# Will this change to a Trainium2 kernel pass its check?

The kernel runs 3 model parts in a row (vith, minicpm2, bitnet) on the 8 cores of one Trainium2 chip. It is written with Tile and Bass and kept as a source tree under src/, which a build step joins into one file. The check builds it, runs it in the instruction-level simulator with the race detector on, and compares the outputs with a reference. The source before the change passes.

## The change

~~~diff
--- a/src/bitnet/cache.py
+++ b/src/bitnet/cache.py
@@ -5,8 +5,7 @@
 def load_keys(k, stream):
     tile = k.buf("b_kn")
     src = k.ins["bitnet_k_past"].rearrange("b h s e -> (b h s) e").rearrange("(g p i) e -> p g i e", p=P, i=RUN)
-    half = PAIRS // RUN // 2
-    stream.fill(tile, [(tile[:, s, :, :], src[:, s, :, :]) for s in (slice(0, half), slice(half, PAIRS // RUN))])
+    stream.fill(tile, [(tile[:], src)])
 def load_values(k, stream):
     tile = k.buf("b_vn")
     src = k.ins["bitnet_v_past"].rearrange("b h (c i) e -> i c (b h) e", i=RUN)
--- a/src/bitnet/plan.py
+++ b/src/bitnet/plan.py
@@ -7,12 +7,12 @@
 SHARDS |= {f"bitnet_{n}": (ALL, None, None, None) for n in ("k_past", "v_past")}
 VECTORS = [("bitnet_g_a", c.TILES, P)]
 LOADS = [
-    Load("b_wqkv", "bitnet_w_q", pieces=2, cols=(0, Q_OWN)),
+    Load("b_wqkv", "bitnet_w_q", cols=(0, Q_OWN)),
     Load("b_wqkv", "bitnet_w_k", cols=(Q_OWN, Q_OWN + KV_OWN)),
     Load("b_wqkv", "bitnet_w_v", cols=(Q_OWN + KV_OWN, Q_OWN + 2 * KV_OWN)),
-    Load("b_wo", "bitnet_w_o", pieces=2),
-    Load("b_wg", "bitnet_w_gate", "(p k) n -> p k n", pieces=2),
-    Load("b_wu", "bitnet_w_up", "(p k) n -> p k n", pieces=2),
+    Load("b_wo", "bitnet_w_o"),
+    Load("b_wg", "bitnet_w_gate", "(p k) n -> p k n"),
+    Load("b_wu", "bitnet_w_up", "(p k) n -> p k n"),
 ]
 def plan(a):
     a.buf("b_kn", (P, PAIRS // 4, 4, c.HD), BF16, "v_attn", "v_ffnA")
--- a/src/common/stream.py
+++ b/src/common/stream.py
@@ -1,25 +1,30 @@
 from dataclasses import dataclass
-from src.common.dims import P
+from src.common.dims import P, size
 from src.common.order import wait_for
-RING = 6
+RING = 4
+PIECE = 256 * 1024
 @dataclass
 class Load:
     buf: str
     src: str
     layout: str = "(k p) n -> p k n"
     p: int = P
-    pieces: int = 1
     cols: tuple = ()
 class Stream:
     def __init__(self, k):
         self.k, self.n = k, 0
         self.sems = [k.tc.alloc_semaphore(f"stream{i}") for i in range(RING)]
     def fill(self, tile, copies, after=None):
-        sem = self.sems[self.n % RING]
-        self.n += 1
-        with self.k.tc.tile_critical(name=f"load{self.n}", done={(sem, 16 * len(copies)): [tile[:]]}) as section:
-            for dst, src in copies:
-                self.k.nc.sync.dma_start(out=dst, in_=src).then_inc(sem, 16)
+        sync, self.n = self.k.nc.sync, self.n + 1
+        pieces = [p for dst, src in copies for p in split(dst, src)]
+        turns = [len(range(j, len(pieces), RING)) for j in range(RING)]
+        done = {(self.sems[j], 16 * n): [tile[:]] for j, n in enumerate(turns) if n}
+        with self.k.tc.tile_critical(name=f"load{self.n}", done=done) as section:
+            for i, (dst, src) in enumerate(pieces):
+                sem, turn = self.sems[i % RING], i // RING
+                if turn:
+                    sync.wait_ge(sem, 16 * turn)
+                sync.dma_start(out=dst, in_=src).then_inc(sem, 16)
         if after is not None:
             wait_for(self.k, section, after, "this load must not compete with the exchange before")
     def issue(self, loads, gate=False):
@@ -28,12 +33,16 @@
             tile, copies = self.k.buf(buf), []
             for load in (x for x in loads if x.buf == buf):
                 src = self.k.ins[load.src].rearrange(load.layout, p=load.p)
-                n = src.shape[1]
                 a, b = load.cols or (0, src.shape[2])
-                for i in range(load.pieces):
-                    lo, hi = n * i // load.pieces, n * (i + 1) // load.pieces
-                    copies.append((tile[: load.p, lo:hi, a:b], src[:, lo:hi, :]))
+                copies.append((tile[: load.p, :, a:b], src))
             self.fill(tile, copies, after)
+def split(dst, src):
+    total = size(dst.dtype)
+    for d in dst.shape:
+        total *= d
+    k, n = dst.shape[1], -(-total // PIECE)
+    step = max(1, k // n)
+    return [(dst[:, i : min(i + step, k)], src[:, i : min(i + step, k)]) for i in range(0, k, step)]
 def burst(k, name, tile, copies, engine):
     sem = k.tc.alloc_semaphore(name)
     with k.tc.tile_critical(name=name, done={(sem, 16 * len(copies)): [tile[:]]}):
--- a/src/minicpm2/plan.py
+++ b/src/minicpm2/plan.py
@@ -11,10 +11,10 @@
     Load("m_wqkv", "minicpm2_w_q", cols=(0, Q)),
     Load("m_wqkv", "minicpm2_w_k", cols=(Q, Q + K)),
     Load("m_wqkv", "minicpm2_w_v", cols=(Q + K, Q + 2 * K)),
-    Load("m_wo", "minicpm2_w_o", "(p k) n -> p k n", pieces=6),
-    Load("m_wg", "minicpm2_w_gate", pieces=2),
-    Load("m_wu", "minicpm2_w_up", pieces=2),
-    Load("m_wdown", "minicpm2_w_down", p=c.FF_P, pieces=2),
+    Load("m_wo", "minicpm2_w_o", "(p k) n -> p k n"),
+    Load("m_wg", "minicpm2_w_gate"),
+    Load("m_wu", "minicpm2_w_up"),
+    Load("m_wdown", "minicpm2_w_down", p=c.FF_P),
 ]
 PHASES = {"A": ("v_ffnB", "m_qkvA", "m_qkvB", "m_ffnA", "m_ffnB"), "B": ("m_qkvA", "m_qkvB", "m_ffnA", "m_ffnB", "b_qkv")}
 def plan(a):
--- a/src/vith/plan.py
+++ b/src/vith/plan.py
@@ -21,9 +21,9 @@
     Load("v_wv", "vith_w_v", "(p k) n -> p k n"),
 ]
 LOADS = [
-    Load("v_wo", "vith_w_o", "(p k) n -> p k n", pieces=5),
-    Load("v_wup", "vith_w_up", pieces=2),
-    Load("v_wdown", "vith_w_down", pieces=2),
+    Load("v_wo", "vith_w_o", "(p k) n -> p k n"),
+    Load("v_wup", "vith_w_up"),
+    Load("v_wdown", "vith_w_down"),
 ]
 def plan(a):
     a.buf("v_x", (P, CHUNKS, c.D), BF16, "start", "v_qkv")
~~~

## Review

Nothing has been printed yet beyond the change itself, which replaces one semaphore per load by four shared ones with waits between pieces. This read opens the old src/common/stream.py: how does the old code pick a semaphore, what done counts does it state, and what does wait_for receive as its section?

~~~text
$ cat -n src/common/stream.py | sed -n '1,60p'
1	from dataclasses import dataclass
2	from src.common.dims import P
3	from src.common.order import wait_for
4	RING = 6
5	@dataclass
6	class Load:
7	    buf: str
8	    src: str
9	    layout: str = "(k p) n -> p k n"
10	    p: int = P
11	    pieces: int = 1
12	    cols: tuple = ()
13	class Stream:
14	    def __init__(self, k):
15	        self.k, self.n = k, 0
16	        self.sems = [k.tc.alloc_semaphore(f"stream{i}") for i in range(RING)]
17	    def fill(self, tile, copies, after=None):
18	        sem = self.sems[self.n % RING]
19	        self.n += 1
20	        with self.k.tc.tile_critical(name=f"load{self.n}", done={(sem, 16 * len(copies)): [tile[:]]}) as section:
21	            for dst, src in copies:
22	                self.k.nc.sync.dma_start(out=dst, in_=src).then_inc(sem, 16)
23	        if after is not None:
24	            wait_for(self.k, section, after, "this load must not compete with the exchange before")
25	    def issue(self, loads, gate=False):
26	        after = self.k.latest if gate else None
27	        for buf in dict.fromkeys(load.buf for load in loads):
28	            tile, copies = self.k.buf(buf), []
29	            for load in (x for x in loads if x.buf == buf):
30	                src = self.k.ins[load.src].rearrange(load.layout, p=load.p)
31	                n = src.shape[1]
32	                a, b = load.cols or (0, src.shape[2])
33	                for i in range(load.pieces):
34	                    lo, hi = n * i // load.pieces, n * (i + 1) // load.pieces
35	                    copies.append((tile[: load.p, lo:hi, a:b], src[:, lo:hi, :]))
36	            self.fill(tile, copies, after)
37	def burst(k, name, tile, copies, engine):
38	    sem = k.tc.alloc_semaphore(name)
39	    with k.tc.tile_critical(name=name, done={(sem, 16 * len(copies)): [tile[:]]}):
40	        for dst, src in copies:
41	            engine.dma_start(out=dst, in_=src).then_inc(sem, 16)
~~~

The old fill uses one semaphore per load, in turn over six (lines 4, 18), states done as 16 times the number of copies (line 20), and hands wait_for the section (line 24). The new one waits inside the section at 16 times turn, counted from zero. What do the library and docs say of tile_critical, its done counts, and clears between sections?

~~~text
$ grep -rnE 'tile_critical|[Cc]ritical.*(done|clear|semaphore)|def alloc_semaphore' lib/concourse
(library or docs, not printed)
~~~

The search named tile_rust.pyi, with alloc_semaphore at line 734 and tile_critical at line 849; clears between sections were not in those lines. This read opens tile_critical from line 845 on: what counts may done state, who clears the semaphores, and may two sections share a semaphore or wait inside the body?

~~~text
$ cat -n lib/concourse/tile_rust.pyi | sed -n '845,922p'
(library or docs, not printed)
~~~

The stub gives only the signature of tile_critical, with done as a map from semaphore and count to tensors; who clears, and whether sections may share a semaphore, is not in those lines. What do the docs say on done= and on semaphores used again by a later section?

~~~text
$ grep -rnE 'done=|tile_critical|alloc_semaphore' docs
(library or docs, not printed)
~~~

The grep pointed to docs/trainium-docs/programming-models/02-tile.md, where line 147 says that several sections may use one semaphore, as the counts in done start anew on entering each section, and line 173 speaks of resets. This read opens lines 116 to 178: do wait_ge values in the body also count from the entry, and what must the rules of a shared semaphore meet?

~~~text
$ cat -n docs/trainium-docs/programming-models/02-tile.md | sed -n '116,178p'
(library or docs, not printed)
~~~

The doc (02-tile.md lines 157 and 161) says of a semaphore listed in done that its count at entry is added to the body's own wait_ge and that an increment waits for the previous section's full count; the build stops if Tile can tell by counting that a body's increments miss the largest listed value. Open hazards: a caller whose shapes break split, a leftover pieces field, an order cycle on the sync engine through shared semaphores, a gated load. Where are fill, size, pieces, sync and wait_for used?

~~~text
$ grep -rnE '\.fill\(|stream\.|Stream|pieces|RING|def size|\.sync\b|wait_for|\.latest|\.issue\(|load_keys|load_values|burst\(' src
src/minicpm2/rope.py:7:    burst(k, "rope_rows", rows, [(rows[:, i, :, :], k.ins[n].rearrange("(t p) f -> p t f", p=P)) for i, n in enumerate(names)], k.nc.sync)
src/minicpm2/plan.py:14:    Load("m_wo", "minicpm2_w_o", "(p k) n -> p k n", pieces=6),
src/minicpm2/plan.py:15:    Load("m_wg", "minicpm2_w_gate", pieces=2),
src/minicpm2/plan.py:16:    Load("m_wu", "minicpm2_w_up", pieces=2),
src/minicpm2/plan.py:17:    Load("m_wdown", "minicpm2_w_down", p=c.FF_P, pieces=2),
src/minicpm2/ffn.py:13:            k.latest = accumulate(nc, acc[:, i, :], [(k.buf(w)[:, m, cols], by_owner(h, m)) for m in range(c.TILES)])
src/minicpm2/qkv.py:12:        k.latest = accumulate(nc, acc[:, i, :], [(w[:, m, i * P : (i + 1) * P], in_order(hg, m, g)) for m in range(c.TILES)])
src/schedule.py:13:from src.common.stream import Stream
src/schedule.py:39:    stream = Stream(k)
src/schedule.py:50:    stream.issue(v_plan.QKV_LOADS)
src/schedule.py:63:    stream.issue(v_plan.LOADS)
src/schedule.py:72:    b_cache.load_keys(k, stream)
src/schedule.py:73:    stream.issue(m_plan.LOADS[:4])
src/schedule.py:82:    loads = [(2 + i, call(stream.issue, [load], True), 0) for i, load in enumerate(m_plan.LOADS[4:])]
src/schedule.py:87:    run(weave(qkv, (1, call(stream.issue, b_plan.LOADS[:3], True), 0)))
src/schedule.py:90:    run(weave(m_qkv.heads(k, B), (1, call(b_cache.load_values, k, stream), 0)))
src/schedule.py:94:    ffn = [(2, m_out_proj.project(k, B), 0), *spread(second, 3), (9, call(stream.issue, b_plan.LOADS[3:4], True), 0)]
src/schedule.py:95:    ffn += [(10, call(v_handover.store, k), 0), (11, call(stream.issue, b_plan.LOADS[4:5], True), 0)]
src/schedule.py:103:    stream.issue(b_plan.LOADS[5:], True)
src/common/down.py:10:            k.latest = accumulate(k.nc, acc[:, m, :], [(w[: cfg.FF_P, f, cols], hid[: cfg.FF_P, f, :]) for f in range(cfg.FF_TILES)])
src/common/dims.py:13:def size(dtype):
src/common/banks.py:3:RINGS = {
src/common/banks.py:10:assert sum(RINGS.values()) == 8
src/common/banks.py:15:            for name, n in RINGS.items()
src/common/stream.py:3:from src.common.order import wait_for
src/common/stream.py:4:RING = 6
src/common/stream.py:11:    pieces: int = 1
src/common/stream.py:13:class Stream:
src/common/stream.py:16:        self.sems = [k.tc.alloc_semaphore(f"stream{i}") for i in range(RING)]
src/common/stream.py:18:        sem = self.sems[self.n % RING]
src/common/stream.py:22:                self.k.nc.sync.dma_start(out=dst, in_=src).then_inc(sem, 16)
src/common/stream.py:24:            wait_for(self.k, section, after, "this load must not compete with the exchange before")
src/common/stream.py:26:        after = self.k.latest if gate else None
src/common/stream.py:33:                for i in range(load.pieces):
src/common/stream.py:34:                    lo, hi = n * i // load.pieces, n * (i + 1) // load.pieces
src/common/stream.py:36:            self.fill(tile, copies, after)
src/common/stream.py:37:def burst(k, name, tile, copies, engine):
src/common/order.py:2:def wait_for(k, later, earlier, reason):
src/common/vectors.py:20:    burst(k, "vectors", rows, copies, k.nc.sync)
src/common/kernel.py:8:        self.latest = None
(60 lines in all)
~~~

In the printed lines, stream.py line 36 calls fill, inside issue, and src/schedule.py (lines 50 to 103) calls issue and the cache loaders; the pieces= arguments printed lie in minicpm2, but 20 of 60 lines were cut, and size is at dims.py line 13. This read opens src/schedule.py: in which order do the loads run, what are they gated on, and what else shares the sync engine?

~~~text
$ cat -n src/schedule.py | sed -n '30,109p'
30	from src.vith import qkv as v_qkv
31	from src.vith.config import C as V
32	PHASES = [
33	    "start", "v_qkv", "v_attn", "v_out", "v_ffnA", "v_ffnB",
34	    "m_qkvA", "m_qkvB", "m_ffnA", "m_ffnA2", "m_ffnB", "b_qkv", "b_attn", "b_out", "b_ffn", "end",
35	]
36	DRAM = {"y0": (V.T, V.D), "y1": (M.T, M.D), "y2": (N.T, N.D)}
37	SENDS = 25
38	def program(k, stack):
39	    stream = Stream(k)
40	    vith_start(k, stream)
41	    k.wire = Wire(k, stack, SENDS, DRAM)
42	    keys = vith_middle(k, stream)
43	    vith_to_minicpm2(k, stream, keys)
44	    minicpm2_to_bitnet(k, stream)
45	    bitnet(k, stream)
46	def vith_start(k, stream):
47	    pid = k.nc.gpsimd.partition_id()
48	    v_norm_in.load(k)
49	    v_norm_in.load_gains(k)
50	    stream.issue(v_plan.QKV_LOADS)
51	    v_norm_in.load_bias(k)
52	    vectors.load(k)
53	    consts.make(k)
54	    v_norm_in.normalize(k, 0)
55	    v_norm_in.normalize_on_act(k, 1)
56	    v_norm_in.load_own_rows(k, pid)
57	    v_norm_in.prepare(k)
58	    v_norm_in.turn(k, A)
59	    v_norm_in.normalize(k, 2)
60	    vectors.turn(k)
61	    v_qkv.prepare(k)
62	    v_norm_in.normalize(k, 3)
63	    stream.issue(v_plan.LOADS)
64	    m_rope.load(k)
65	    b_rope.load(k)
66	    b_out_proj.load_gain(k)
67	    run(v_qkv.run(k, A))
68	    v_norm_in.turn(k, B)
69	    small = chain(*(call(v_norm_in.turn_own_rows, k, g) for g in (A, B)), m_rope.make(k), call(b_rope.make, k))
70	    run(weave(v_qkv.run(k, B), *spread(small, 2)))
71	def vith_middle(k, stream):
72	    b_cache.load_keys(k, stream)
73	    stream.issue(m_plan.LOADS[:4])
74	    run(v_attention.run(k))
75	    keys = b_cache.turn_keys(k)
76	    run(v_out_proj.project(k, A))
77	    run(weave(v_out_proj.normalize(k, A), *spread(keys, 1, times=3)))
78	    run(v_out_proj.project(k, B))
79	    run(weave(v_out_proj.normalize(k, B), *spread(keys, 1, times=3)))
80	    return keys
81	def vith_to_minicpm2(k, stream, keys):
82	    loads = [(2 + i, call(stream.issue, [load], True), 0) for i, load in enumerate(m_plan.LOADS[4:])]
83	    run(weave(v_ffn.run(k, A), *spread(keys, 1, times=9), *loads))
84	    first = chain(call(v_handover.finish, k, A), m_norm_in.run(k, A))
85	    run(weave(v_ffn.run(k, B), *spread(first, 5)))
86	    qkv = chain(m_qkv.heads(k, A), call(v_handover.finish, k, B))
87	    run(weave(qkv, (1, call(stream.issue, b_plan.LOADS[:3], True), 0)))
88	    run(weave(m_attention.run(k, A), *spread(m_norm_in.run(k, B), 1), (3, v_handover.rows(k, A), 0)))
89	def minicpm2_to_bitnet(k, stream):
90	    run(weave(m_qkv.heads(k, B), (1, call(b_cache.load_values, k, stream), 0)))
91	    run(m_out_proj.project(k, A))
92	    run(weave(m_attention.run(k, B), *spread(m_out_proj.normalize(k, A), 1), (6, v_handover.rows(k, B), 0)))
93	    second = m_out_proj.normalize(k, B)
94	    ffn = [(2, m_out_proj.project(k, B), 0), *spread(second, 3), (9, call(stream.issue, b_plan.LOADS[3:4], True), 0)]
95	    ffn += [(10, call(v_handover.store, k), 0), (11, call(stream.issue, b_plan.LOADS[4:5], True), 0)]
96	    run(weave(m_ffn.run(k, A), *ffn))
97	    first = chain(call(m_handover.finish, k, A), b_norm_in.run(k))
98	    ffn = [*spread(first, 5, times=4), (8, m_handover.turn_rows(k, A), 0), (9, call(b_norm_in.send_rows, k), 0)]
99	    ffn += [(10, chain(call(b_norm_in.in_order, k), call(b_qkv.run, k), call(b_qkv.send, k)), 0)]
100	    run(weave(m_ffn.run(k, B), *ffn))
101	def bitnet(k, stream):
102	    m_handover.send_rows(k, A)
103	    stream.issue(b_plan.LOADS[5:], True)
104	    b_attention.run(k)
105	    b_attention.send(k)
106	    m_handover.finish(k, B)
107	    run(m_handover.turn_rows(k, B))
108	    b_out_proj.project(k)
109	    b_out_proj.send(k)
~~~

The printed loads are traced in one program order, with gates from line 82 on, and vith_start issues the QKV loads at line 50 and the rest at 63. Of other work on sync, the search before showed the bursts in minicpm2/rope.py line 7 and common/vectors.py line 20. This looks up the rest: which lines name sync, which call fill, and what shape and lifetime does each loaded buffer have?

~~~text
$ grep -rnE 'nc\.sync|stream\.fill|pieces=[0-9]+, cols|v_.*pieces|a\.buf\("([vmb]_w[a-z]+|b_[kv]n)"|a\.buf\((f|name|n|w|buf)|Engine.*SP|for .*a\.buf' src
src/minicpm2/rope.py:7:    burst(k, "rope_rows", rows, [(rows[:, i, :, :], k.ins[n].rearrange("(t p) f -> p t f", p=P)) for i, n in enumerate(names)], k.nc.sync)
src/minicpm2/plan.py:25:    a.buf("m_wqkv", (P, c.TILES, Q + 2 * K), BF16, "v_attn", "m_qkvB")
src/minicpm2/plan.py:26:    a.buf("m_wo", (P, c.TILES, c.D), BF16, "v_attn", "m_ffnA")
src/minicpm2/plan.py:27:    a.buf("m_wg", (P, c.TILES, c.FF_TILES * c.FF_P), BF16, "v_ffnA", "m_ffnB")
src/minicpm2/plan.py:28:    a.buf("m_wu", (P, c.TILES, c.FF_TILES * c.FF_P), BF16, "v_ffnA", "m_ffnB")
src/minicpm2/plan.py:29:    a.buf("m_wdown", (c.FF_P, c.FF_TILES, c.D), BF16, "v_ffnA", "m_ffnB")
src/minicpm2/plan.py:36:        a.buf(f"m_x{g.name}", (P, c.TILES, n), BF16, arrive, out)
src/minicpm2/plan.py:37:        a.buf(f"m_h{g.name}", (P, c.TILES, n), BF16, arrive, attn)
src/minicpm2/plan.py:38:        a.buf(f"m_mix{g.name}", (P, g.chunks, c.COLS), BF16, attn, out)
src/minicpm2/plan.py:39:        a.buf(f"m_mixT{g.name}", (P, c.TILES, n), BF16, out, out)
src/minicpm2/plan.py:40:        a.buf(f"m_x1{g.name}", (P, c.TILES, n), F32, out, leave)
src/minicpm2/plan.py:41:        a.buf(f"m_h2{g.name}", (P, c.TILES, n), BF16, out, ffn)
src/minicpm2/plan.py:42:        a.buf(f"m_hid{g.name}", (c.FF_P, c.FF_TILES, g.tokens), BF16, ffn, ffn)
src/minicpm2/plan.py:43:        a.buf(f"m_part{g.name}", (P, CORES, c.TILES, n), BF16, ffn, leave)
src/minicpm2/plan.py:44:        a.buf(f"m_y{g.name}", (P, c.TILES, n), BF16, leave, "b_attn")
src/minicpm2/plan.py:45:        a.buf(f"m_rows{g.name}", (n, c.D), BF16, leave, "b_out")
src/common/stream.py:22:                self.k.nc.sync.dma_start(out=dst, in_=src).then_inc(sem, 16)
src/common/vectors.py:20:    burst(k, "vectors", rows, copies, k.nc.sync)
src/common/exchange.py:13:        arena.buf(f"box_{name}", (p, cols), BF16, first, last)
src/common/exchange.py:14:    arena.buf(f"box_{SUMS}", (P, 8), F32, first, last)
src/vith/norm_in.py:11:        nc.sync.dma_start(out=x[:, t, :], in_=k.ins["vith_x"][t * P : (t + 1) * P, :])
src/vith/norm_in.py:16:    burst(k, "bias_v", k.buf("v_bv"), [(k.buf("v_bv")[:], k.ins["vith_b_v"].unsqueeze(0))], k.nc.sync)
src/vith/plan.py:24:    Load("v_wo", "vith_w_o", "(p k) n -> p k n", pieces=5),
src/vith/plan.py:25:    Load("v_wup", "vith_w_up", pieces=2),
src/vith/plan.py:26:    Load("v_wdown", "vith_w_down", pieces=2),
src/vith/plan.py:37:        a.buf(w, (P, c.TILES, c.COLS), BF16, "start", "v_qkv")
src/vith/plan.py:38:    a.buf("v_wo", (P, c.TILES, c.D), BF16, "start", "v_out")
src/vith/plan.py:39:    a.buf("v_wup", (P, c.TILES, c.FF_TILES * P), BF16, "start", "v_ffnB")
src/vith/plan.py:40:    a.buf("v_wdown", (P, c.FF_TILES, c.D), BF16, "start", "v_ffnB")
src/vith/plan.py:46:        a.buf(f"v_xs{g.name}", (n, c.D), BF16, "start", "v_attn")
src/vith/plan.py:47:        a.buf(f"v_x{g.name}", (P, c.TILES, n), F32, "start", "v_out")
src/vith/plan.py:48:        a.buf(f"v_mix{g.name}", (P, g.chunks, c.COLS), BF16, "v_attn", "v_out")
src/vith/plan.py:49:        a.buf(f"v_mixT{g.name}", (P, c.TILES, n), BF16, "v_out", "v_out")
src/vith/plan.py:50:        a.buf(f"v_x1{g.name}", (P, c.TILES, n), F32, "v_out", after)
src/vith/plan.py:51:        a.buf(f"v_h2{g.name}", (P, c.TILES, n), BF16, "v_out", ffn)
src/vith/plan.py:52:        a.buf(f"v_hid{g.name}", (P, c.FF_TILES, g.tokens), BF16, ffn, ffn)
src/vith/plan.py:53:        a.buf(f"v_part{g.name}", (P, CORES, c.TILES, n), BF16, ffn, after)
src/vith/plan.py:54:        a.buf(f"v_rows{g.name}", (n, c.D), BF16, after, "m_qkvB")
src/bitnet/rope.py:10:    burst(k, "b_rope_rows", rows, copies, k.nc.sync)
src/bitnet/plan.py:10:    Load("b_wqkv", "bitnet_w_q", pieces=2, cols=(0, Q_OWN)),
(51 lines in all)
~~~

The weight buffers printed have three dimensions, the second equal to the layout's k where shown; sync carries bursts, vith_x loads (norm_in.py line 11) and stream loads in the printed lines, though 11 of 51 matches were cut. This read opens src/common/order.py: does wait_for put its dependency on the section's first instruction, and is it Sync or NoSync?

~~~text
$ cat -n src/common/order.py | sed -n '1,30p'
1	from concourse import mybir
2	def wait_for(k, later, earlier, reason):
3	    info = mybir.DependencyInfo(mybir.DependencyClass.Sync, mybir.DependencyReason.DATA)
4	    k.tc.add_manual_dep(later, earlier.ins.name, info, reason=reason)
~~~

Alongside order.py, src/bitnet/cache.py holds the key loader and the value loader, whose stream.fill call must fit the new split. This read opens it: what shapes and how many dimensions do the destination and source slices of load_values have, and which readers use b_kn and b_vn?

~~~text
$ cat -n src/bitnet/cache.py | sed -n '1,45p'
1	from src.bitnet.config import PAIRS, PAST
2	from src.common.dims import BF16, P
3	RUN = 4
4	PART = PAST // RUN
5	def load_keys(k, stream):
6	    tile = k.buf("b_kn")
7	    src = k.ins["bitnet_k_past"].rearrange("b h s e -> (b h s) e").rearrange("(g p i) e -> p g i e", p=P, i=RUN)
8	    half = PAIRS // RUN // 2
9	    stream.fill(tile, [(tile[:, s, :, :], src[:, s, :, :]) for s in (slice(0, half), slice(half, PAIRS // RUN))])
10	def load_values(k, stream):
11	    tile = k.buf("b_vn")
12	    src = k.ins["bitnet_v_past"].rearrange("b h (c i) e -> i c (b h) e", i=RUN)
13	    stream.fill(tile, [(tile[i * PART : (i + 1) * PART, :, :], src[i]) for i in range(RUN)], k.latest)
14	def turn_keys(k):
15	    kn, kT = k.buf("b_kn"), k.buf("b_kT")
16	    for g in range(PAIRS // RUN):
17	        ps = k.bank("sc", (P, RUN, P), BF16)
18	        for i in range(RUN):
19	            k.nc.tensor.transpose(ps[:, i, :], kn[:, g, i, :], k.buf("ident")[:])
20	        out = kT[:, g * RUN : (g + 1) * RUN, :].rearrange("e a (i c) -> e i a c", i=RUN)
21	        k.copy(out, ps.rearrange("e i (a c) -> e i a c", a=RUN))
22	        yield
~~~

Lines 3 and 4 of order.py add a Sync dependency on an earlier instruction to the section given; which body instruction carries the wait was not shown. In cache.py line 13 the value slices show three dimensions on the destination; the readers of b_vn were not shown. This read opens src/common/dims.py: does size accept BF16 and return a number of bytes?

~~~text
$ cat -n src/common/dims.py | sed -n '1,30p'
1	from concourse import mybir
2	P = 128
3	CORES = 8
4	WORLD = [list(range(CORES))]
5	F32 = mybir.dt.float32
6	BF16 = mybir.dt.bfloat16
7	ALU = mybir.AluOpType
8	ACT = mybir.ActivationFunctionType
9	AX = mybir.AxisListType
10	CHUNKS = 4
11	OWN = 16
12	BANK_F32 = 512
13	def size(dtype):
14	    return 4 if dtype == F32 else 2
~~~

The new split reads the shape and dtype of each destination slice, and these slices are cut from the tile returned by k.buf. This read opens src/common/kernel.py: what does buf return, how is its memory placed, and under which name, so that reuse of its bytes is ordered?

~~~text
$ cat -n src/common/kernel.py | sed -n '1,50p'
1	from src.common.dims import BANK_F32, F32, P
2	class Kernel:
3	    def __init__(self, tc, ins, outs, arena, banks, small):
4	        self.tc, self.nc, self.outs = tc, tc.nc, outs
5	        self.ins = {name: t[:] for name, t in ins.items()}
6	        self.arena, self.banks, self.small = arena, banks, small
7	        self.turn = 0
8	        self.latest = None
9	    def buf(self, name):
10	        return self.arena.tile(name)
11	    def bank(self, ring, shape, dtype=F32):
12	        return self.banks.take(ring, shape, dtype)
13	    def scratch(self, shape, dtype, tag, bufs):
14	        return self.small.tile(list(shape), dtype, name=tag, tag=tag, bufs=bufs)
15	    def copy(self, out, in_):
16	        self.turn ^= 1
17	        if self.turn:
18	            self.latest = self.nc.vector.tensor_copy(out, in_)
19	        else:
20	            self.latest = self.nc.scalar.copy(out, in_)
~~~

Line 14 of dims.py shows that size returns 2 bytes for BF16 and 4 for F32, so split gets a positive total; kernel.py line 10 delegates buf to arena.tile, so those lines did not show memory placement, which stays open. The remaining question: does the changed kernel build, run free of races and match the reference?

## Verdict

1. Change: the change cuts loads into pieces, spreads them over four semaphores, and waits on sync before a semaphore's next piece.
2. Before: stream.py lines 18 to 22 used one of six semaphores per load, without waits inside a load.
3. Counts: the body has the done totals, 16 per piece of each semaphore. For a semaphore listed in done, 02-tile.md line 157 says Tile adds the entry count to the body's own wait_ge and holds an increment back until the section before has reached its full count. Each wait follows its own DMAs on the same engine, so a semaphore has at most one piece in flight. Closed by that page.
4. Readers: by line 147, a tile listed under more than one key counts as finished once every one of them is reached. Closed.
5. Split: dims.py line 14 gives positive sizes, step is at least 1, and ranges cover dimension 1. Destination shapes in cache.py and the printed plan lines fit; some bitnet shapes were not read.
6. Queue order, the heaviest risk: sync now blocks inside loads, and loads follow one another. schedule.py lines 50 to 103 trace the loads printed there in one order; gates use k.latest, an earlier instruction. The new waits need only DMAs already started, so a cycle is unlikely. Scheduler order and some sync users were not read, so this stays open.
7. Reuse of bytes: lifetimes in the plans do not change, but arena.tile was not read. Open, likely harmless.

Forecast: passes.

## The check

~~~text
tile_stack_vith_minicpm2_bitnet.py: 48 modules, 1492 lines
Relative error of output 0 in the simulator: 3.507e-03
Relative error of output 1 in the simulator: 3.944e-03
Relative error of output 2 in the simulator: 6.907e-03
1 passed
~~~

## What the pass rests on

The check passed with errors of 3.507e-03, 3.944e-03 and 6.907e-03; it did not show which guard matters. The old fill ran several copies on one semaphore without waits, so the wait_ge between pieces is likely dispensable. The question here: does a reader's wait on each semaphore its load used carry the safety of a load?

A load is now spread over up to four semaphores, and the done map lists its tile under each one used, so Tile lets a reader start only when all counts are reached. The patch lists the tile under the first semaphore only and leaves the others empty. All counts and waits on sync stay true, but for a reader of a weight, done then lists the tile only at the count of pieces 0, 4, 8 and so on of its load, while the last pieces on the other semaphores can still be writing. The race detector should report a DMA write against a later read.

~~~diff
--- a/src/common/stream.py
+++ b/src/common/stream.py
@@ -18,7 +18,7 @@
         sync, self.n = self.k.nc.sync, self.n + 1
         pieces = [p for dst, src in copies for p in split(dst, src)]
         turns = [len(range(j, len(pieces), RING)) for j in range(RING)]
-        done = {(self.sems[j], 16 * n): [tile[:]] for j, n in enumerate(turns) if n}
+        done = {(self.sems[j], 16 * n): [tile[:]] if j == 0 else [] for j, n in enumerate(turns) if n}
         with self.k.tc.tile_critical(name=f"load{self.n}", done=done) as section:
             for i, (dst, src) in enumerate(pieces):
                 sem, turn = self.sems[i % RING], i // RING
~~~

Data race: the build succeeds, and the simulator stops with a RaceCondition between a stream DMA's write of a weight tile and a read of that tile, likely in the vith part.

~~~text
tile_stack_vith_minicpm2_bitnet.py: 48 modules, 1492 lines
E   concourse.bass_interp.WorkerRaceCondition: Worker process crashed during simulation: 1 (exit code 1), 2 (exit code 1), 3 (exit code 1), 4 (exit code 1), 5 (exit code 1), 6 (exit code 1), 7 (exit code 1), 8 (exit code 1)
E   Worker 1 raised bass_rust.RaceCondition: Single-core race (core 0)
E   READ(v_wv_144) without proper synchronization with prior op WRITE(v_wv_144) that updates stream1 to 48, but this READ only waited on stream1 >= 32. The prior op is SDMA packets on HWDGE queue of SP (qSPDynamicHW) engines 0,1,2,3,4,5,6,7,8,9,10,11,12,13,14,15 (#9 on engine 0).
E   Prior Instruction I-148 :  SP DMACopy wait:S[stream1]>=32 out=[dt.bfloat16@v_wv_144_set+800:[[1600, 128], [1, 800]]] in=[dt.bfloat16@vith_w_v_set+800:[[1600, 128], [1, 800]]] queue=qSPDynamicHW mode=Copy oob_is_err=True cce_op=AluOpType.bypass single_packet=False ant_dge_precooked=True  update:S[stream1]+=16 layer=timed_kernel
E   Current Instruction I-422 :  PE Matmult out=[dt.float32@mm_416_set:[[512, 128], [1, 160]]] in=[dt.bfloat16@v_wv_144_set+800:[[1600, 128], [1, 160]], dt.bfloat16@v_hT_222_set+2560:[[5120, 128], [1, 128]]] start_tensor_calc=False stop_tensor_calc=False tile_size=(128, 128) tile_position=(0, 0) ldweights=False  layer=timed_kernel
E   Prior WRITE AP: PhysicalAccessPattern(ap=[[1600, 128], [1, 800]], offset=800, dtype=dt.bfloat16, dynamic_ap_info=None, memref='v_wv_144', memsetref='v_wv_144_set', shape_register=None, bass_ap=None)
E   Current READ AP: PhysicalAccessPattern(ap=[[1600, 128], [1, 160]], offset=800, dtype=dt.bfloat16, dynamic_ap_info=None, memref='v_wv_144', memsetref='v_wv_144_set', shape_register=None, bass_ap=None)
E   Shadow view of prior WRITE:28
E   Shadow view of current READ:213
E   Prior Instruction Traceback:
E     File "test_sim_stack_vith_minicpm2_bitnet.py", line 1161, in test_tile_stack_vith_minicpm2_bitnet
E       _rtest()
E     File "test_sim_stack_vith_minicpm2_bitnet.py", line 867, in test_tile_stack_vith_minicpm2_bitnet
E       _ret = tile_stack_vith_minicpm2_bitnet_kernel(tc, ins, outs)
E     File "src/main.py:30, in tile_stack_vith_minicpm2_bitnet_kernel
E       schedule__program(common_kernel__Kernel(tc, ins, outs, arena, banks, small), stack)
E     File "src/schedule.py:40, in schedule__program
E       schedule__vith_start(k, stream)
E     File "src/schedule.py:50, in schedule__vith_start
E       stream.issue(vith_plan__QKV_LOADS)
E     File "src/common/stream.py:38, in issue
E       self.fill(tile, copies, after)
E     File "src/common/stream.py:27, in fill
E       sync.dma_start(out=dst, in_=src).then_inc(sem, 16)
E   Current Instruction Traceback:
E     File "test_sim_stack_vith_minicpm2_bitnet.py", line 1161, in test_tile_stack_vith_minicpm2_bitnet
E       _rtest()
E     File "test_sim_stack_vith_minicpm2_bitnet.py", line 867, in test_tile_stack_vith_minicpm2_bitnet
E       _ret = tile_stack_vith_minicpm2_bitnet_kernel(tc, ins, outs)
E     File "src/main.py:30, in tile_stack_vith_minicpm2_bitnet_kernel
E       schedule__program(common_kernel__Kernel(tc, ins, outs, arena, banks, small), stack)
E     File "src/schedule.py:40, in schedule__program
E       schedule__vith_start(k, stream)
E     File "src/schedule.py:67, in schedule__vith_start
E       common_weave__run(vith_qkv__run(k, common_groups__A))
E     File "src/common/weave.py:3, in common_weave__run
E       for _ in s:
E     File "src/vith/qkv.py:28, in vith_qkv__run
E       yield from vith_qkv__values(k, g)
E     File "src/vith/qkv.py:22, in vith_qkv__values
...
E     File "src/common/matmul.py:4, in common_matmul__accumulate
E       inst = nc.tensor.matmul(out, lhsT=lhsT, rhs=rhs, start=i == 0, stop=i == last)
E   caused by RuntimeError: in instruction I-422: OpDebugInfo(OpDebugInfoData { op_name: None, tensorizer_id: None, filename: Some("tile_stack_vith_minicpm2_bitnet.py"), lineno: Some(347), bass_funcname: Some("common_matmul__accumulate"), kernel_name: Some("test_tile_stack_vith_minicpm2_bitnet:timed_kernel"), 
E   (The other workers' errors are in this exception's `raised`, and on stderr.)
1 failed
~~~

## Why

In the changed src/common/stream.py, fill spreads a load's pieces over the stream semaphores and lists the tile in done under each one used, at 16 per piece. By 02-tile.md, a tile listed in done under more than one key counts as finished once each is reached. The broken run bears this out: with the tile listed under the first semaphore alone, the detector raised RaceCondition. A PE read of v_wv had waited on stream1 only to 32, while the SP DMA that wrote those bytes raises stream1 to 48. The runs do not isolate the wait_ge between pieces or the ring of four.

In the versions that passed, fill listed the loaded tile under every semaphore its copies incremented, at their full count; with some of those listings emptied, a read raced with a copy.

Read before the verdict: src/common/stream.py:1-60, lib/concourse/tile_rust.pyi:845-922, docs/trainium-docs/programming-models/02-tile.md:116-178, src/schedule.py:30-109, src/common/order.py:1-30, src/bitnet/cache.py:1-45, src/common/dims.py:1-30, src/common/kernel.py:1-50.
